# Will this change to a Trainium2 kernel pass its check?

The kernel runs 3 model parts in a row (whispd, granmoe, helium) on the 8 cores of one Trainium2 chip. It is written with Tile and Bass and kept as a source tree under src/, which a build step joins into one file. The check builds it, runs it in the instruction-level simulator with the race detector on, and compares the outputs with a reference. The source before the change passes.

## The change

~~~diff
--- a/src/common/stream.py
+++ b/src/common/stream.py
@@ -1,6 +1,6 @@
 RING = 8
 class Load:
-    def __init__(self, name, dst, src, after=(), ahead=5):
+    def __init__(self, name, dst, src, after=(), ahead=RING):
         self.name, self.dst, self.src, self.after, self.ahead = name, dst, src, after, ahead
 def slot(k, i):
     return k.sem(f"stream.{i % RING}")
--- a/src/granmoe/experts.py
+++ b/src/granmoe/experts.py
@@ -12,7 +12,7 @@
     seen = {(w, block(slot)) for w in ("wg", "wu") for slot in order[: order.index(slots[0])]}
     for slot in slots:
         if e == 0:
-            wait(k, k.pe, ("cache.copied", 1), ("cache.copied_dve", 2))
+            wait(k, k.pe, ("mlp.act", 2), ("mlp.part", 2))
             tokens.ready(k, k.pe, slot)
         if slot == 0:
             wait(k, k.pe, ("moe.fd", 4 * e + 4))
@@ -52,6 +52,7 @@
 def emit(k, index):
     order = tokens.ORDER
     products(k, 0, order, index)
+    fold.expert(k, 1, index)
     hidden(k, 0)
     for e in range(1, EXPERTS):
         products(k, e, order[:4], index)
--- a/src/granmoe/loads.py
+++ b/src/granmoe/loads.py
@@ -1,9 +1,12 @@
+from src.common.exchange import WITHIN
 from src.common.stream import Load
 from src.granmoe.config import BLOCKS, EXPERTS
+from src.whispd.handover import ARRIVED
 def vectors(k):
     gain = k.ins["granmoe_g_m"]
     rows = [(k.t.moe_gain_in[:, s : s + n], gain[f : f + 128 * n].rearrange("(p c) -> p c", c=n)) for s, f, n in BLOCKS]
     return rows + [(k.t.gates[:], k.ins["granmoe_gates"][:, :])]
+GATES = {"wu0.2": (("heads2", WITHIN), ("heads2.left", WITHIN)), "wu1.0": (("y0", ARRIVED),)}
 def block(slot):
     return slot // 2 * 2
 def weights(k):
@@ -16,6 +19,7 @@
                 out += [Load(f"{short}{e}.{s + c}", dst[:, s + c : s + c + 2, :], rows[:, c : c + 2, :]) for c in range(0, n, 2)]
         rows, dst = k.ins["granmoe_w_down"][e].rearrange("(p c) n -> p c n", c=4), getattr(k.t, f"wd{e}")
         out += [Load(f"wd{e}.{c}", dst[:, c, :], rows[:, c, :]) for c in range(4)]
-    first = next(i for i, load in enumerate(out) if load.name.startswith("wg1"))
-    return out[:first], out[first:]
+    for load in out:
+        load.after = GATES.get(load.name, ())
+    return out
 
--- a/src/helium/qkv.py
+++ b/src/helium/qkv.py
@@ -22,6 +22,7 @@
     _slots(k, CHUNKS, heads).then_inc(k.sem("hel.pe"), 1)
     for i in range(2):
         need(k, pe, index, f"wv_h.{i}")
+    wait(k, pe, ("cache.copied_dve", 1))
     for first in (0, CHUNKS):
         last = _slots(k, first, [(ps[5][:, 0:B], t.wv_h, 0)])
     last.then_inc(k.sem("hel.pe"), 1)
--- a/src/schedule.py
+++ b/src/schedule.py
@@ -10,8 +10,7 @@
 from src.whispd import biases, cross_attn, cross_kv, cross_q, handover, loads, mlp, norms, out_proj, qkv, self_attn
 NORM = 18
 def emit(k):
-    early, late = granmoe_loads.weights(k)
-    every = loads.weights(k) + early + helium_loads.caches(k) + late + helium_loads.weights(k)
+    every = loads.weights(k) + granmoe_loads.weights(k) + helium_loads.caches(k) + helium_loads.weights(k)
     index = {load.name: i for i, load in enumerate(every)}
     enter(k, every)
     whispd(k, index)
@@ -107,7 +106,6 @@
     mlp.seed(k)
     warm.spin(k, 36, bank=3)
     granmoe_tokens.gain(k)
-    fold.expert(k, 0, index)
     consts.emit_folds(k)
     cache.rotation(k)
     out_proj.project(k, "heads2", index, "wco", t.mix_all2)
@@ -120,13 +118,11 @@
     tables.logs(k)
     mlp.down(k, index)
     handover.scatter(k)
-    fold.expert(k, 1, index)
+    fold.expert(k, 0, index)
     handover.emit(k)
 def granmoe(k, index):
     cache.zeros(k)
     exchange.blank_elsewhere(k, k.t.y0_rest, k.t.y1, k.t.y2)
-    for n in range(3):
-        cache.keys(k, n, index)
     granmoe_tokens.turned(k)
     granmoe_tokens.factor(k)
     tables.silu(k)
@@ -135,9 +131,11 @@
     combine.part(k)
 def helium(k, index):
     tables.logs(k)
-    warm.spin(k, 16, bank=3)
     combine.scatter_helium(k)
+    cache.keys(k, 0, index)
+    cache.keys(k, 1, index)
     combine.gather_helium(k)
+    cache.keys(k, 2, index)
     warm.spin(k, 16, bank=4)
     helium_tokens.emit(k)
     combine.scattered(k)
--- a/src/whispd/loads.py
+++ b/src/whispd/loads.py
@@ -1,4 +1,5 @@
-from src.common.stream import Load
+from src.common.exchange import WITHIN
+from src.common.stream import RING, Load
 from src.common.vectors import as_row, by_partition
 from src.whispd import config as c
 GAINS = {"g_a": c.GAIN_A, "b_a": c.BIAS_A, "g_c": c.GAIN_C, "b_c": c.BIAS_C, "g_m": c.GAIN_M, "b_m": c.BIAS_M}
@@ -19,14 +20,18 @@
     return [vector(k, v) for v in GROUPS[name]]
 def below_x(k):
     return [(k.t.x[96:97, i, :], as_row(k.ins["whispd_b_o"][:])) for i in range(2)]
-def _rows(k, dst, name, pieces=1):
+def _rows(k, dst, name, pieces=1, aheads=(), after=()):
     w, src, n = getattr(k.t, dst), k.ins["whispd_" + name].rearrange("(p c) n -> p c n", c=6), 6 // pieces
-    return [Load(f"{dst}.{i}", w[:, n * i : n * i + n, :], src[:, n * i : n * i + n, :], ahead=6 if pieces == 6 else 5) for i in range(pieces)]
+    out = [Load(f"{dst}.{i}", w[:, n * i : n * i + n, :], src[:, n * i : n * i + n, :]) for i in range(pieces)]
+    for load, ahead in zip(out, aheads):
+        load.ahead = ahead
+    out[0].after = after
+    return out
 def weights(k):
     mem = k.ins["whispd_mem"].rearrange("(p i) d -> p i d", p=128)
     mem = [Load(f"mem.{a}", k.t.mem[:, a:b, :], mem[:, a:b, :]) for a, b in ((0, 1), (1, 3), (3, 6))]
     down = k.ins["whispd_w_down"].rearrange("(m p) n -> p m n", p=128)
-    down = [Load(f"wdown.{m}", k.t.wdown[:, m, :], down[:, m, :], ahead=6) for m in range(6)]
+    down = [Load(f"wdown.{m}", k.t.wdown[:, m, :], down[:, m, :], ahead=3 if m < 3 else RING) for m in range(6)]
     return [
         Load("x", k.t.x[0:96], k.ins["whispd_x"].rearrange("(p r) d -> r p d", p=2)),
         mem[0],
@@ -38,9 +43,9 @@
         *_rows(k, "wv", "w_v"),
         mem[2],
         *_rows(k, "wo", "w_o", 6),
-        *_rows(k, "wcq", "w_cq"),
-        *_rows(k, "wco", "w_co", 6),
-        *_rows(k, "wup", "w_up", 6),
+        *_rows(k, "wcq", "w_cq", after=(("heads", WITHIN), ("heads.left", WITHIN))),
+        *_rows(k, "wco", "w_co", 6, (5,) * 6),
+        *_rows(k, "wup", "w_up", 6, (5, 5, 5, 5, 3, 3)),
         *down,
     ]
 
~~~

## Review

The change alters load gates, load lookahead, the place of fold.expert and cache.keys, and two waits. This look asks how src/common/stream.py uses ahead, after and the stream semaphores.

~~~text
$ cat -n src/common/stream.py | sed -n '1,70p'
1	RING = 8
2	class Load:
3	    def __init__(self, name, dst, src, after=(), ahead=5):
4	        self.name, self.dst, self.src, self.after, self.ahead = name, dst, src, after, ahead
5	def slot(k, i):
6	    return k.sem(f"stream.{i % RING}")
7	def complete(k, engine, i):
8	    engine.wait_ge(slot(k, i), 16 * (i // RING + 1))
9	def issue(k, loads, first=0, end=None):
10	    for i, load in list(enumerate(loads))[first:end]:
11	        for name, count in load.after:
12	            k.sp.wait_ge(k.sem(name), count)
13	        for before in sorted({i - load.ahead, i - RING}):
14	            if before >= 0:
15	                complete(k, k.sp, before)
16	        k.sp.dma_start(out=load.dst, in_=load.src).then_inc(slot(k, i), 16)
17	def need(k, engine, index, name):
18	    complete(k, engine, index[name])
~~~

Stream loads wait on their after gates and on loads i-ahead and i-8, at stream.py lines 9 to 16. The diff moves several calls in src/schedule.py. This look asks in what order the unchanged schedule emits its calls.

~~~text
$ cat -n src/schedule.py | sed -n '1,80p'
1	from src.common import consts, exchange, stream, tables, vectors, warm
2	from src.common.order import wait
3	from src.granmoe import combine, experts, fold
4	from src.granmoe import loads as granmoe_loads
5	from src.granmoe import tokens as granmoe_tokens
6	from src.helium import attend, cache, output
7	from src.helium import loads as helium_loads
8	from src.helium import qkv as helium_qkv
9	from src.helium import tokens as helium_tokens
10	from src.whispd import biases, cross_attn, cross_kv, cross_q, handover, loads, mlp, norms, out_proj, qkv, self_attn
11	NORM = 18
12	def emit(k):
13	    early, late = granmoe_loads.weights(k)
14	    every = loads.weights(k) + early + helium_loads.caches(k) + late + helium_loads.weights(k)
15	    index = {load.name: i for i, load in enumerate(every)}
16	    enter(k, every)
17	    whispd(k, index)
18	    granmoe(k, index)
19	    helium(k, index)
20	    settle(k)
21	def enter(k, every):
22	    stream.issue(k, every, 0, 1)
23	    vectors.fetch(k, k.sp, "gain", loads.group(k, "gain"))
24	    stream.issue(k, every, 1)
25	    tables.logs(k)
26	    k.locate()
27	    vectors.fetch(k, k.pool, "keys", loads.group(k, "keys"))
28	    consts.emit(k)
29	    consts.below_keys(k, 0, 3)
30	    vectors.fetch(k, k.pool, "values", loads.group(k, "values"))
31	    vectors.fetch(k, k.pool, "out", loads.below_x(k))
32	    exchange.meet(k)
33	    for name in ("cross", "mlp"):
34	        vectors.fetch(k, k.pool, name, loads.group(k, name))
35	    vectors.fetch(k, k.pool, "granmoe", granmoe_loads.vectors(k))
36	    vectors.fetch(k, k.pool, "helium", helium_loads.vectors(k))
37	def whispd(k, index):
38	    self_attention(k, index)
39	    cross_attention(k, index)
40	    feed_forward(k, index)
41	def self_attention(k, index):
42	    t = k.t
43	    wait(k, k.pe, ("consts.pool", 1), ("consts.dve", 2))
44	    warm.spin(k, 30, bank=3)
45	    norms.statistics(k, index)
46	    norms.normalize(k)
47	    cross_kv.turned(k, 0, index)
48	    cross_kv.lifted(k, 0)
49	    norms.first_gains(k)
50	    qkv.seed(k)
51	    biases.keys(k)
52	    norms.turn_in(k)
53	    cross_kv.product_keys(k, 0, index)
54	    cross_kv.keys_copied(k, 0)
55	    consts.below_keys(k, 3, 8)
56	    cross_kv.product_values(k, 0, index)
57	    cross_kv.values_copied(k, 0)
58	    qkv.queries(k, index)
59	    qkv.keys(k, index)
60	    cross_kv.turned(k, 1, index)
61	    cross_kv.lifted(k, 1)
62	    self_attn.scores(k)
63	    self_attn.maxima(k)
64	    consts.below_keys(k, 8, 12)
65	    qkv.values(k, index)
66	    self_attn.rows(k)
67	    biases.values(k)
68	    self_attn.shift(k)
69	    self_attn.mix(k)
70	    cross_kv.product_keys(k, 1, index)
71	    self_attn.turned(k)
72	    cross_kv.keys_copied(k, 1)
73	    out_proj.gather(k, "heads", t.mix_t, t.mix_all, ("self.dve", 7))
74	    source_tiles(k, index)
75	    out_proj.project(k, "heads", index, "wo", t.mix_all)
76	def source_tiles(k, index):
77	    for i in range(1, 4):
78	        cross_kv.turned(k, i + 1, index)
79	        cross_kv.lifted(k, i + 1)
80	        if i > 1:
~~~

The moved calls of the diff lie from line 107 of src/schedule.py on. This look asks what the rest of the schedule emits around them.

~~~text
$ cat -n src/schedule.py | sed -n '81,160p'
81	            cross_kv.product_keys(k, i, index)
82	            cross_kv.keys_copied(k, i)
83	        cross_kv.product_values(k, i, index)
84	        cross_kv.values_copied(k, i)
85	    cross_kv.turned(k, 5, index)
86	    cross_kv.lifted(k, 5)
87	    cross_kv.piece(k, 0)
88	    out_proj.seed_x(k, index)
89	    cross_q.seed(k)
90	    norms.other_gains(k)
91	def cross_attention(k, index):
92	    t = k.t
93	    cross_kv.product_keys(k, 4, index)
94	    cross_kv.product_values(k, 4, index)
95	    cross_kv.product_keys(k, 5, index)
96	    norms.before_cross(k)
97	    cross_kv.keys_copied(k, 4)
98	    cross_kv.keys_copied(k, 5)
99	    cross_kv.values_copied(k, 4)
100	    cross_kv.product_values(k, 5, index)
101	    cross_kv.values_copied(k, 5)
102	    cross_q.emit(k, index)
103	    cross_kv.piece(k, 1)
104	    cross_attn.emit(k, lambda: out_proj.seed_bias(k))
105	    cross_attn.finish(k)
106	    out_proj.gather(k, "heads2", t.mix_t2, t.mix_all2, ("cross.mix_t", 1))
107	    mlp.seed(k)
108	    warm.spin(k, 36, bank=3)
109	    granmoe_tokens.gain(k)
110	    fold.expert(k, 0, index)
111	    consts.emit_folds(k)
112	    cache.rotation(k)
113	    out_proj.project(k, "heads2", index, "wco", t.mix_all2)
114	def feed_forward(k, index):
115	    warm.spin(k, NORM, bank=3)
116	    norms.before_mlp(k)
117	    tables.gelu(k)
118	    mlp.up(k, index)
119	    mlp.quarter(k)
120	    tables.logs(k)
121	    mlp.down(k, index)
122	    handover.scatter(k)
123	    fold.expert(k, 1, index)
124	    handover.emit(k)
125	def granmoe(k, index):
126	    cache.zeros(k)
127	    exchange.blank_elsewhere(k, k.t.y0_rest, k.t.y1, k.t.y2)
128	    for n in range(3):
129	        cache.keys(k, n, index)
130	    granmoe_tokens.turned(k)
131	    granmoe_tokens.factor(k)
132	    tables.silu(k)
133	    granmoe_tokens.eighth(k)
134	    experts.emit(k, index)
135	    combine.part(k)
136	def helium(k, index):
137	    tables.logs(k)
138	    warm.spin(k, 16, bank=3)
139	    combine.scatter_helium(k)
140	    combine.gather_helium(k)
141	    warm.spin(k, 16, bank=4)
142	    helium_tokens.emit(k)
143	    combine.scattered(k)
144	    helium_qkv.project(k, index)
145	    helium_qkv.rotate(k)
146	    attend.scores(k)
147	    attend.soft(k)
148	    attend.turned(k)
149	    attend.mix(k, index)
150	    combine.output(k)
151	    output.residual(k)
152	    warm.spin(k, 12, bank=7)
153	    output.emit(k, index)
154	def settle(k):
155	    exchange.landed(k, k.pool, "meet")
156	    within = exchange.WITHIN
157	    sent = {"meet": 16, "heads": within, "kv.in0": 16, "kv.in1": 16, "heads2": within, "slices": within, "x2_in": 16, "x2": 16, "y1_in": 16, "mix_h": 16, "y1": 8}
158	    exchange.left(k, k.pool, *sent.items())
159	    exchange.left_by_some(k, "y0", 2 * within, handover.READERS)
160	    exchange.left_by_some(k, "y0_rest", 8, handover.OTHERS)
~~~

The unchanged schedule was shown: fold.expert for 0 at line 110, for 1 at 123, cache.keys at 129, warm.spin bank 3 at 138. This look asks what granmoe loads issue and into which tiles.

~~~text
$ cat -n src/granmoe/loads.py | sed -n '1,40p'
1	from src.common.stream import Load
2	from src.granmoe.config import BLOCKS, EXPERTS
3	def vectors(k):
4	    gain = k.ins["granmoe_g_m"]
5	    rows = [(k.t.moe_gain_in[:, s : s + n], gain[f : f + 128 * n].rearrange("(p c) -> p c", c=n)) for s, f, n in BLOCKS]
6	    return rows + [(k.t.gates[:], k.ins["granmoe_gates"][:, :])]
7	def block(slot):
8	    return slot // 2 * 2
9	def weights(k):
10	    out = []
11	    for e in range(EXPERTS):
12	        for short, name in (("wg", "gate"), ("wu", "up")):
13	            src, dst = k.ins["granmoe_w_" + name], getattr(k.t, f"{short}{e}")
14	            for s, f, n in BLOCKS:
15	                rows = src[e, f : f + 128 * n, :].rearrange("(p c) n -> p c n", c=n)
16	                out += [Load(f"{short}{e}.{s + c}", dst[:, s + c : s + c + 2, :], rows[:, c : c + 2, :]) for c in range(0, n, 2)]
17	        rows, dst = k.ins["granmoe_w_down"][e].rearrange("(p c) n -> p c n", c=4), getattr(k.t, f"wd{e}")
18	        out += [Load(f"wd{e}.{c}", dst[:, c, :], rows[:, c, :]) for c in range(4)]
19	    first = next(i for i, load in enumerate(out) if load.name.startswith("wg1"))
20	    return out[:first], out[first:]
~~~

This look asks what engines and waits fold.expert uses.

~~~text
$ cat -n src/granmoe/fold.py | sed -n '1,60p'
1	from src.common.kinds import ADD, FN, MUL
2	from src.common.order import wait
3	from src.common.stream import need
4	from src.granmoe.loads import block
5	REPEAT = 6
6	def expert(k, e, index):
7	    t = k.t
8	    for m, w in enumerate(("wg", "wu")):
9	        rows = getattr(t, f"{w}{e}")
10	        need(k, k.act, index, f"{w}{e}.{block(REPEAT)}")
11	        need(k, k.dve, index, f"{w}{e}.{block(0)}")
12	        for c in (0, 1):
13	            n = 4 * e + 2 * m + c
14	            gain = lambda slot: t.moe_gain[:, slot : slot + 1]
15	            wait(k, k.act, ("moe.fd", max(n - 1, 0)), ("moe.gain", 1))
16	            k.act.activation(out=t.repeat[:, n % 2, :], in_=rows[:, REPEAT + c, :], func=FN.Copy, scale=gain(REPEAT + c)).then_inc(k.sem("moe.fa"), 1)
17	            wait(k, k.dve, ("moe.fa", n + 1), ("moe.gain", 1))
18	            k.dve.scalar_tensor_tensor(out=rows[:, c, :], in0=rows[:, c, :], scalar=gain(c), in1=t.repeat[:, n % 2, :], op0=MUL, op1=ADD).then_inc(k.sem("moe.fd"), 1)
~~~

The diff changes a wait in src/granmoe/experts.py and puts fold.expert(k, 1, index) inside emit. This look asks what order and semaphore counts the experts use.

~~~text
$ cat -n src/granmoe/experts.py | sed -n '1,80p'
1	from src.common import exchange
2	from src.common.kinds import FN, MUL
3	from src.common.matmul import chain
4	from src.common.order import wait
5	from src.common.stream import need
6	from src.common.transpose import turn
7	from src.granmoe import fold, tokens
8	from src.granmoe.config import EXPERTS
9	from src.granmoe.loads import block
10	def products(k, e, slots, index):
11	    t, ring, order = k.t, e % 2, tokens.ORDER
12	    seen = {(w, block(slot)) for w in ("wg", "wu") for slot in order[: order.index(slots[0])]}
13	    for slot in slots:
14	        if e == 0:
15	            wait(k, k.pe, ("cache.copied", 1), ("cache.copied_dve", 2))
16	            tokens.ready(k, k.pe, slot)
17	        if slot == 0:
18	            wait(k, k.pe, ("moe.fd", 4 * e + 4))
19	        for w, bank, done, used in (("wg", 4, "moe.g", "moe.silu"), ("wu", 6, "moe.u", "moe.hid")):
20	            if slot == order[0] and e >= 2:
21	                wait(k, k.pe, (used, e - 1))
22	            if (w, block(slot)) not in seen:
23	                need(k, k.pe, index, f"{w}{e}.{block(slot)}")
24	                seen.add((w, block(slot)))
25	            last = k.pe.matmul(k.ps[bank + ring][:, :], lhsT=t.h_m[:, slot, :], rhs=getattr(t, f"{w}{e}")[:, slot, :], start=slot == order[0], stop=slot == order[-1], skip_group_check=True)
26	            if slot == order[-1]:
27	                last.then_inc(k.sem(done), 1)
28	def hidden(k, e):
29	    t, ring = k.t, e % 2
30	    wait(k, k.act, ("moe.g", e + 1), ("moe.hid", max(e - 1, 0)), ("moe.rs", 2))
31	    k.act.activation(out=t.silu[:, ring, :], in_=k.ps[4 + ring][:, :], func=FN.Silu, scale=t.moe_rstd[:, 0:1]).then_inc(k.sem("moe.silu"), 1)
32	    wait(k, k.dve, ("moe.u", e + 1), ("moe.silu", e + 1), ("moe.t", max(e - 1, 0)), ("moe.gated", 1))
33	    k.dve.scalar_tensor_tensor(out=t.hidden[:, ring, :], in0=k.ps[6 + ring][:, :], scalar=t.gated[:, e : e + 1], in1=t.silu[:, ring, :], op0=MUL, op1=MUL).then_inc(k.sem("moe.hid"), 1)
34	def turned(k, e):
35	    t, ring = k.t, e % 2
36	    wait(k, k.pe, ("moe.hid", e + 1), ("moe.hid_t", max(e - 1, 0)))
37	    turn(k.pe, [(k.pb[2 + ring][:, 128 * c : 128 * c + 128], t.hidden[:, ring, c:512:4]) for c in range(4)], t.ident).then_inc(k.sem("moe.t"), 1)
38	    wait(k, k.dve, ("moe.t", e + 1))
39	    if e == 0:
40	        exchange.left(k, k.dve, *((name, exchange.WITHIN) for name in ("slices", "heads", "heads2")))
41	    k.dve.tensor_copy(out=t.hidden_t[:, ring], in_=k.pb[2 + ring][:, 0:512].rearrange("f (c t) -> f c t", c=4)).then_inc(k.sem("moe.hid_t"), 1)
42	def down(k, e, index):
43	    t = k.t
44	    wait(k, k.pe, ("moe.hid_t", e + 1))
45	    for n in (0, 1):
46	        for c in range(4):
47	            if n == 0:
48	                need(k, k.pe, index, f"wd{e}.{c}")
49	            last = chain(k.pe, k.ps[n][:, :], [(t.hidden_t[:, e % 2, c, :], getattr(t, f"wd{e}")[:, c, 512 * n : 512 * n + 512])], opens=e == 0 and c == 0)
50	        if e == EXPERTS - 1:
51	            last.then_inc(k.sem("moe.y"), 1)
52	def emit(k, index):
53	    order = tokens.ORDER
54	    products(k, 0, order, index)
55	    hidden(k, 0)
56	    for e in range(1, EXPERTS):
57	        products(k, e, order[:4], index)
58	        turned(k, e - 1)
59	        if e < 3:
60	            fold.expert(k, e + 1, index)
61	        products(k, e, order[4:], index)
62	        hidden(k, e)
63	        down(k, e - 1, index)
64	    turned(k, EXPERTS - 1)
65	    down(k, EXPERTS - 1, index)
~~~

The diff moves cache.keys behind the experts and drops their wait on cache.copied. This look asks what cache.keys reads, writes and increments.

~~~text
$ cat -n src/helium/cache.py | sed -n '1,80p'
1	from src.common.kinds import ADD, FREE, MUL
2	from src.common.order import wait
3	from src.common.stream import need
4	from src.common.transpose import turn
5	from src.helium.config import E
6	GROUP = 8
7	def zeros(k):
8	    wait(k, k.pool, ("mlp.down", 2))
9	    for i, (tensor, value) in enumerate(((k.t.q_sparse, 0.0), (k.t.ones_all, 1.0))):
10	        wait(k, k.pool, ("cache.zero", i))
11	        k.pool.memset(tensor[:], value).then_inc(k.sem("cache.zero"), 1)
12	def rotation(k):
13	    t, dve, d = k.t, k.dve, k.sem("rot.dve")
14	    even, odd = slice(0, 127, 2), slice(1, 128, 2)
15	    wait(k, dve, ("vec.helium", 80))
16	    dve.tensor_copy(out=t.hel_gain[:], in_=t.hel_gain_in[:]).then_inc(d, 1)
17	    dve.tensor_reduce(out=t.turn_by[:, 0:1], in_=t.ident[:, even], axis=FREE, op=ADD).then_inc(d, 1)
18	    dve.tensor_copy(out=t.turn_by[:, 3:4], in_=t.cos_in[:]).then_inc(d, 1)
19	    dve.wait_ge(d, 3)
20	    dve.tensor_scalar(out=t.turn_by[:, 1:2], in0=t.turn_by[:, 0:1], scalar1=2.0, scalar2=-1.0, op0=MUL, op1=ADD).then_inc(d, 1)
21	    dve.wait_ge(d, 4)
22	    dve.tensor_tensor(out=t.turn_by[:, 2:3], in0=t.turn_by[:, 1:2], in1=t.sin_in[:], op=MUL).then_inc(d, 1)
23	    dve.tensor_scalar(out=t.turned_cos[:], in0=t.ident[:], scalar1=t.turn_by[:, 3:4], scalar2=None, op0=MUL).then_inc(d, 1)
24	    dve.wait_ge(d, 6)
25	    for out, src in ((even, odd), (odd, even)):
26	        dve.scalar_tensor_tensor(out=t.turn_all[:, out], in0=t.ident[:, src], scalar=t.turn_by[:, 2:3], in1=t.turned_cos[:, out], op0=MUL, op1=ADD).then_inc(d, 1)
27	def keys(k, n, index):
28	    t, bank = k.t, k.pb[5 + n]
29	    need(k, k.pe, index, f"k_cache.{n}")
30	    turn(k.pe, [(bank[:, E * i : E * i + E], t.k_cache[:, GROUP * n + i, :]) for i in range(GROUP)], t.ident).then_inc(k.sem("cache.turned"), 1)
31	    engine = k.act if n == 1 else k.dve
32	    wait(k, engine, ("cache.turned", n + 1), ("mlp.down", 2))
33	    copy = engine.copy if n == 1 else engine.tensor_copy
34	    copy(out=t.keys_t[:, GROUP * n : GROUP * n + GROUP, 0:E], in_=bank[:, :].rearrange("e (b s) -> e b s", b=GROUP)).then_inc(k.sem("cache.copied" if n == 1 else "cache.copied_dve"), 1)
~~~

Expert products use banks 4 to 7 and cache.keys banks 5 to 7. The change imports ARRIVED from src/whispd/handover.py and gates wu1.0 on y0. This look asks what the file imports, how ARRIVED is set and who increments y0.

~~~text
$ cat -n src/whispd/handover.py | sed -n '1,34p'
1	from src.common import exchange, warm
2	from src.common.matmul import chain
3	from src.common.order import wait
4	from src.whispd.out_proj import HALVES
5	OWN, READ = 24, 128
6	READERS = (0, 1, 2, 3, 4, 5)
7	OTHERS = (5, 6, 7)
8	ARRIVED = exchange.EACH * len(READERS)
9	def _rows(rank, lo, hi):
10	    first = OWN * rank
11	    return max(first, lo), min(first + OWN, hi)
12	def _cut(k, dst, lo, hi):
13	    def of_rank(rank):
14	        a, b = _rows(rank, lo, hi)
15	        return (dst[a - lo : b - lo], k.t.own[a - OWN * rank : b - OWN * rank]) if a < b else None
16	    return of_rank
17	def scatter(k):
18	    t = k.t
19	    wait(k, k.pool, ("mlp.part", 2))
20	    exchange.within_half(k, "slices", lambda g, member: (t.slices[OWN * g : OWN * g + OWN], t.part[OWN * member : OWN * member + OWN]))
21	def emit(k):
22	    t = k.t
23	    warm.spin(k, 14, bank=4)
24	    exchange.landed(k, k.pe, "slices", exchange.WITHIN)
25	    wait(k, k.pe, ("consts.dve", 7))
26	    for bank, lo, hi in HALVES:
27	        chain(k.pe, k.ps[2 + bank][0:OWN, 0 : hi - lo], [(t.fold24[:], t.slices[:, lo:hi])], opens=True).then_inc(k.sem("hand.pe"), 1)
28	    wait(k, k.act, ("hand.pe", 1))
29	    k.act.copy(out=t.own[:, 0:512], in_=k.ps[2][0:OWN, :]).then_inc(k.sem("hand.act"), 1)
30	    wait(k, k.dve, ("hand.pe", 2))
31	    k.dve.tensor_copy(out=t.own[:, 512:768], in_=k.ps[3][0:OWN, 0:256]).then_inc(k.sem("hand.dve"), 1)
32	    wait(k, k.pool, ("hand.act", 1), ("hand.dve", 1))
33	    exchange.to_all(k, "y0", _cut(k, t.y0, 0, READ))
34	    exchange.to_root(k, "y0_rest", _cut(k, t.y0_rest, READ, 192))
~~~

WITHIN is the count of the new gates on heads, heads.left, heads2 and heads2.left. This look asks who increments these semaphores, and by how much.

~~~text
$ cat -n src/common/exchange.py | sed -n '1,49p'
1	from src.common import routes
2	LANDED = 16
3	EACH = 8
4	WITHIN = 4 * EACH
5	ROOT = 0
6	def meet(k):
7	    k.pool.remote_sem_update_broadcast(k.sem("meet"), k.sem("meet.left"), replica_group_size=8)
8	def gather(k, name, out, src, pattern, **sizes):
9	    return k.pool.remote_dma_broadcast_einops(out, src, k.sem(name), k.sem(name + ".left"), repeat=pattern, sizes=sizes or None)
10	def scatter(k, name, out, src, pattern, **sizes):
11	    return k.pool.remote_dma_broadcast_einops(out, src, k.sem(name), k.sem(name + ".left"), rearrange=pattern, sizes=sizes or None)
12	def within_half(k, name, out_src):
13	    for arm, rank in routes.arms(k):
14	        for member in range(4):
15	            to = rank // 4 * 4 + member
16	            routes.send(k, arm, to, routes.engines(rank, to), *out_src(rank % 4, member), name)
17	def across_halves(k, name, moves):
18	    for arm, rank in routes.arms(k):
19	        for out, src in moves:
20	            routes.send(k, arm, rank ^ 4, routes.engines(rank, rank ^ 4), out, src, name)
21	def to_all(k, name, out_src_of_rank):
22	    for arm, rank in routes.arms(k):
23	        if move := out_src_of_rank(rank):
24	            for to in sorted(range(8), key=lambda to: to // 4 == rank // 4):
25	                routes.send(k, arm, to, routes.engines(rank, to), *move, name)
26	def to_root(k, name, out_src_of_rank):
27	    for arm, rank in routes.arms(k):
28	        if move := out_src_of_rank(rank):
29	            routes.send(k, arm, ROOT, routes.engines(rank, ROOT), *move, name)
30	def landed(k, engine, name, count=LANDED):
31	    engine.wait_ge(k.sem(name), count)
32	def left(k, engine, *sends):
33	    for name, count in sends:
34	        engine.wait_ge(k.sem(name + ".left"), count)
35	def at_root(k, *arrivals):
36	    for _, rank in routes.arms(k):
37	        if rank == ROOT:
38	            for name, count in arrivals:
39	                landed(k, k.pool, name, count)
40	def left_by_some(k, name, count, ranks):
41	    for _, rank in routes.arms(k):
42	        if rank in ranks:
43	            left(k, k.pool, (name, count))
44	def blank_elsewhere(k, *tensors):
45	    for _, rank in routes.arms(k):
46	        for i, tensor in enumerate(tensors if rank != ROOT else ()):
47	            k.pool.wait_ge(k.sem("blank"), i)
48	            k.pool.memset(tensor[:], 0.0).then_inc(k.sem("blank"), 1)
49	            k.pool.wait_ge(k.sem("blank"), i + 1)
~~~

ARRIVED is 8 times 6 readers. The diff adds a wait on cache.copied_dve before the value product of bank 5 in src/helium/qkv.py. This look asks which banks the Helium projections write, and when.

~~~text
$ cat -n src/helium/qkv.py | sed -n '1,45p'
1	from src.common.kinds import FN, MUL
2	from src.common.matmul import chain
3	from src.common.order import wait
4	from src.common.stream import need
5	from src.helium import tokens
6	from src.helium.config import B, CHUNKS, E, G, SCALE, STEP
7	def _slots(k, first, products):
8	    last = None
9	    for s in range(first, first + CHUNKS):
10	        for n, (out, w, at) in enumerate(products):
11	            last = k.pe.matmul(out, lhsT=w[:, s, at : at + E], rhs=k.t.h_h[:, s, :], start=s == 0 and n == 0, stop=s == 2 * CHUNKS - 1, skip_group_check=True)
12	    return last
13	def project(k, index):
14	    t, pe, ps = k.t, k.pe, k.ps
15	    heads = [(ps[4][:, 0:B], t.wq_h, 0), (ps[4][:, B : 2 * B], t.wq_h, E), (ps[4][:, 2 * B : 3 * B], t.wk_h, 0)]
16	    for name in (*(f"wq_h.{i}" for i in range(4)), "wk_h.0", "wk_h.1"):
17	        need(k, pe, index, name)
18	    wait(k, pe, ("hel.dve", 1))
19	    _slots(k, 0, heads)
20	    tokens.factor(k)
21	    wait(k, pe, ("hel.dve", 2))
22	    _slots(k, CHUNKS, heads).then_inc(k.sem("hel.pe"), 1)
23	    for i in range(2):
24	        need(k, pe, index, f"wv_h.{i}")
25	    for first in (0, CHUNKS):
26	        last = _slots(k, first, [(ps[5][:, 0:B], t.wv_h, 0)])
27	    last.then_inc(k.sem("hel.pe"), 1)
28	    wait(k, k.dve, ("hel.pe", 3), ("hel.act", 3))
29	    wide = t.hel_rstd[:].rearrange("p (o b) -> p o b", o=1).broadcast_to([128, G + 1, B])
30	    three = lambda ap: ap.rearrange("p (n b) -> p n b", b=B)
31	    k.dve.tensor_tensor(out=three(t.qk_t[:]), in0=three(ps[4][:, 0 : 3 * B]), in1=wide, op=MUL).then_inc(k.sem("hel.dve"), 1)
32	    wait(k, k.dve, ("hel.pe", 4))
33	    k.dve.tensor_tensor(out=t.v_t[:], in0=ps[5][:, 0:B], in1=t.hel_rstd[:], op=MUL).then_inc(k.sem("hel.dve"), 1)
34	def sparse(tensor):
35	    return tensor[:].rearrange("p (b x) -> p b x", x=STEP)[:, :, 0:33:32]
36	def rotate(k):
37	    t, pe = k.t, k.pe
38	    wait(k, pe, ("hel.dve", 3), ("rot.dve", 8), ("cache.copied_dve", 2), ("cache.copied", 1))
39	    chain(pe, k.ps[6][:, 0 : G * B], [(t.turn_all[:], t.qk_t[:, 0 : G * B])], opens=True).then_inc(k.sem("hel.pe"), 1)
40	    chain(pe, k.ps[7][:, 0:B], [(t.turn_all[:], t.qk_t[:, G * B : 3 * B])], opens=True).then_inc(k.sem("hel.pe"), 1)
41	    wait(k, k.dve, ("hel.pe", 5), ("cache.zero", 1))
42	    queries = k.ps[6][:, 0 : G * B].rearrange("e (g b) -> e b g", g=G)
43	    k.dve.tensor_scalar(out=sparse(t.q_sparse), in0=queries, scalar1=SCALE, scalar2=None, op0=MUL).then_inc(k.sem("hel.dve"), 1)
44	    wait(k, k.act, ("hel.pe", 6))
45	    k.act.copy(out=t.keys_t[:, :, E], in_=k.ps[7][:, 0:B]).then_inc(k.sem("hel.act"), 1)
~~~

PE waits moe.hid 4 (experts.py line 36) before the late key turns, so their banks look free. The experts now wait on mlp.act 2 and mlp.part 2 instead of the cache copies. This look asks who increments these two, and which banks mlp uses.

~~~text
$ cat -n src/whispd/mlp.py | sed -n '1,47p'
1	from src.common import exchange
2	from src.common.kinds import ADD, FN
3	from src.common.matmul import chain, row
4	from src.common.order import wait
5	from src.common.prenorm import ORDER, ready
6	from src.common.stream import need
7	from src.whispd.config import B_DOWN, B_UP, ROWS
8	from src.whispd.out_proj import HALVES
9	def seed(k):
10	    t = k.t
11	    for m in range(6):
12	        row(k.pe, _hidden(k, m), t.rows[0:1, B_UP + 128 * m : B_UP + 128 * m + 128], t.ones[0:1, 0:96], opens=m % 3 == 0)
13	    for bank, lo, hi in HALVES:
14	        row(k.pe, k.ps[6 + bank][0:ROWS, 0 : hi - lo], t.quarter[0:1, 0:96], t.rows[0:1, B_DOWN + lo : B_DOWN + hi], opens=True)
15	def _hidden(k, m):
16	    return k.ps[4 + m // 3][:, m % 3 * 96 : m % 3 * 96 + 96]
17	def up(k, index):
18	    t = k.t
19	    for i in range(6):
20	        need(k, k.pe, index, f"wup.{i}")
21	    for m in range(6):
22	        for c in ORDER:
23	            if m == 0:
24	                ready(k, k.pe, "ln_m", c)
25	            last = chain(k.pe, _hidden(k, m), [(t.wup[:, c, 128 * m : 128 * m + 128], t.h_t[:, c, 0:96])])
26	        if m % 3 == 2:
27	            last.then_inc(k.sem("mlp.up"), 1)
28	    exchange.left(k, k.act, *((f"kv.in{n}", 2 * exchange.EACH) for n in (0, 1)))
29	    for i in range(2):
30	        wait(k, k.act, ("mlp.up", i + 1))
31	        k.act.activation(out=t.hid_t[:, 3 * i : 3 * i + 3, :], in_=k.ps[4 + i][:, 0:288].rearrange("f (m q) -> f m q", m=3), func=FN.Gelu_apprx_tanh).then_inc(k.sem("mlp.act"), 1)
32	def quarter(k):
33	    wait(k, k.act, ("ln_m.dve", 5), ("ln_m.act", 3))
34	    for bank, lo, hi in HALVES:
35	        k.act.mul(k.t.quarter_x[:, lo:hi], k.ps[bank][0:ROWS, 0 : hi - lo], 0.25).then_inc(k.sem("mlp.quarter"), 1)
36	def down(k, index):
37	    t = k.t
38	    for i in range(6):
39	        need(k, k.pe, index, f"wdown.{i}")
40	    for bank, lo, hi in HALVES:
41	        for m in range(6):
42	            wait(k, k.pe, ("mlp.act", m // 3 + 1))
43	            last = chain(k.pe, k.ps[6 + bank][0:ROWS, 0 : hi - lo], [(t.hid_t[:, m, :], t.wdown[:, m, lo:hi])])
44	        last.then_inc(k.sem("mlp.down"), 1)
45	    for bank, lo, hi in HALVES:
46	        wait(k, k.dve, ("mlp.down", bank + 1), ("mlp.quarter", bank + 1))
47	        k.dve.tensor_tensor(out=t.part[:, lo:hi], in0=k.ps[6 + bank][0:ROWS, 0 : hi - lo], in1=t.quarter_x[:, lo:hi], op=ADD).then_inc(k.sem("mlp.part"), 1)
~~~

The order of Whisper loads decides whether the gate before wcq.0 holds back a load that the heads exchange needs. This look asks for that order in src/whispd/loads.py.

~~~text
$ cat -n src/whispd/loads.py | sed -n '20,45p'
20	def below_x(k):
21	    return [(k.t.x[96:97, i, :], as_row(k.ins["whispd_b_o"][:])) for i in range(2)]
22	def _rows(k, dst, name, pieces=1):
23	    w, src, n = getattr(k.t, dst), k.ins["whispd_" + name].rearrange("(p c) n -> p c n", c=6), 6 // pieces
24	    return [Load(f"{dst}.{i}", w[:, n * i : n * i + n, :], src[:, n * i : n * i + n, :], ahead=6 if pieces == 6 else 5) for i in range(pieces)]
25	def weights(k):
26	    mem = k.ins["whispd_mem"].rearrange("(p i) d -> p i d", p=128)
27	    mem = [Load(f"mem.{a}", k.t.mem[:, a:b, :], mem[:, a:b, :]) for a, b in ((0, 1), (1, 3), (3, 6))]
28	    down = k.ins["whispd_w_down"].rearrange("(m p) n -> p m n", p=128)
29	    down = [Load(f"wdown.{m}", k.t.wdown[:, m, :], down[:, m, :], ahead=6) for m in range(6)]
30	    return [
31	        Load("x", k.t.x[0:96], k.ins["whispd_x"].rearrange("(p r) d -> r p d", p=2)),
32	        mem[0],
33	        *_rows(k, "wck", "w_ck"),
34	        *_rows(k, "wcv", "w_cv"),
35	        *_rows(k, "wq", "w_q"),
36	        *_rows(k, "wk", "w_k"),
37	        mem[1],
38	        *_rows(k, "wv", "w_v"),
39	        mem[2],
40	        *_rows(k, "wo", "w_o", 6),
41	        *_rows(k, "wcq", "w_cq"),
42	        *_rows(k, "wco", "w_co", 6),
43	        *_rows(k, "wup", "w_up", 6),
44	        *down,
45	    ]
~~~

The BLOCKS line was not shown, so the block names stay likely. The open question is whether the checker agrees that every moved access is still ordered.

## Verdict

1. The change gates SP loads, widens the default lookahead from 5 to 8 but narrows it for wco, wup and the first three wdown loads, delays folds 0 and 1, and moves the key turns behind the experts.
2. Ring: stream.py line 13 still waits for load i-8, so two loads never share a pending slot. Readers name their own loads.
3. Gates: wcq.0 follows all that heads needs; wu0.2 follows the wdown loads, and y0 needs only expert 0, ahead of wu1.0. The caches now lie behind y0, but the key turns, which read k_cache, moved behind it too. The counts 32 and 48 are the sums of all sends (4 times 8, 6 times 8).
4. Banks 4 to 7 before the experts: mlp.act 2 closes 4 and 5, mlp.part 2 closes 6 and 7, and, through mlp.quarter, 0 and 1.
5. Banks 5 to 7 after the experts: PE waits for moe.hid 4 (experts.py line 36), which includes moe.silu 4. Then bank 5 has the new wait on cache.copied_dve 1; banks 6 and 7 have qkv.py line 38.
6. Folds: moe.fd runs in the order 0, 1, 2, 3; PE waits 4e+4 before slot 0. Fold 1 stands before hidden(0), which it does not need.
7. Open: the BLOCKS values, likely harmless. The gate deadlock weighs most and does not arise.

Forecast: passes.

## The check

~~~text
tile_stack_whispd_granmoe_helium.py: 46 modules, 1631 lines
Relative error of output 0 in the simulator: 4.685e-03
Relative error of output 1 in the simulator: 5.063e-03
Relative error of output 2 in the simulator: 6.052e-03
1 passed
~~~

## What the pass rests on

The check passed, which answers the verdict's main question; BLOCKS stays unread. The weightiest risk was the gate of wu1.0 on y0 against the place of fold 1. This run asks whether the old place of fold 1, before handover.emit, blocks the kernel.

The order guarded is fold.expert(k, 1) after handover.emit. GATES lets SP issue wu1.0 once y0 has reached 48, and fold 1 needs wu1.0 on DVE and wu1.6 on ACT (fold.py lines 10 and 11). Put before handover.emit, it holds ACT and DVE in front of the copies into own that increment hand.act and hand.dve. Pool waits for both before the sends of y0, which cores 0 to 5 make, so those sends wait for loads that wait for y0, and every core should be stuck.

~~~diff
--- a/src/granmoe/experts.py
+++ b/src/granmoe/experts.py
@@ -52,7 +52,6 @@
 def emit(k, index):
     order = tokens.ORDER
     products(k, 0, order, index)
-    fold.expert(k, 1, index)
     hidden(k, 0)
     for e in range(1, EXPERTS):
         products(k, e, order[:4], index)
--- a/src/schedule.py
+++ b/src/schedule.py
@@ -119,6 +119,7 @@
     mlp.down(k, index)
     handover.scatter(k)
     fold.expert(k, 0, index)
+    fold.expert(k, 1, index)
     handover.emit(k)
 def granmoe(k, index):
     cache.zeros(k)
~~~

The run should deadlock: SP likely waits on y0 and ACT and DVE on stream semaphores, while Pool waits on hand.act, on all cores. No race should be reported first.

~~~text
tile_stack_whispd_granmoe_helium.py: 46 modules, 1631 lines
E   concourse.bass_interp.DeadlockException: Deadlock detected!
Core 6 deadlocked waiting for Sem114 (y0), sem=0 is_ge 48 in I-335
Core 6 deadlocked waiting for Sem189 (hand.act), sem=0 is_ge 1 in I-12349
Core 6 deadlocked waiting for Sem107 (stream.5), sem=96 is_ge 112 in I-12315
Core 6 deadlocked waiting for Sem104 (stream.2), sem=96 is_ge 112 in I-12318
Core 6 deadlocked waiting for Sem114 (y0), sem=0 is_ge 48 in I-21195
(cores stuck: [0, 1, 2, 3, 4, 5, 6, 7]; every core's waits and its program are in check.log)
1 failed
~~~

## Why

In src/granmoe/loads.py the change makes SP wait for y0 at 48 before it issues wu1.0, and fold.expert(k, 1) reads wu1. The change moves that fold from before handover.emit into experts.emit, so ACT and DVE first make the copies into own that increment hand.act and hand.dve; Pool waits for both before the sends of y0. With the fold back before handover.emit, all eight cores deadlocked; the waits printed for core 6 name y0, hand.act, stream.5 and stream.2. That run bears out this order alone; the moved key turns, the lookahead, the other gates and the new waits were not isolated. Fold 1 before the copies into own held while wu1.0 had no y0 gate; with the gate, that order deadlocked and fold 1 after them held.

Read before the verdict: src/common/stream.py:1-70, src/schedule.py:1-80, src/schedule.py:81-160, src/granmoe/loads.py:1-40, src/granmoe/fold.py:1-60, src/granmoe/experts.py:1-80, src/helium/cache.py:1-80, src/whispd/handover.py:1-34, src/common/exchange.py:1-49, src/helium/qkv.py:1-45, src/whispd/mlp.py:1-47, src/whispd/loads.py:20-45.
